# Will this change to a Trainium2 kernel pass its check?

The kernel runs 3 model parts in a row (fastc, vitl, phimoe) on the 8 cores of one Trainium2 chip. It is written with Tile and Bass and kept as a source tree under src/, which a build step joins into one file. The check builds it, runs it in the instruction-level simulator with the race detector on, and compares the outputs with a reference. The source before the change passes.

## The change

~~~diff
--- a/src/common/attention.py
+++ b/src/common/attention.py
@@ -7,18 +7,27 @@
     def __init__(self, k, tag, heads, queries, keys, scale, mix, bias, also):
         self.k, self.nc, self.f, self.also = k, k.nc, k.flags, also
         self.dup, self.bias = 2 // len(heads), bias
-        self.heads, self.keys, self.scale, self.mix = heads, keys, scale, mix
+        self.heads, self.scale, self.mix = heads, scale, mix
         self.bufs = {n: k.tile(f"{tag}_{n}") for n in names_of(keys)}
-        self.units = [(h, at) for at in range(0, queries, Q) for h in range(len(heads))]
-        self.n_t = keys // 256
-        one = keys % 1024 != 0
-        self.pieces = [(a, min(512, keys - a)) for a in range(0, keys, 512)] if one else [(0, keys)]
-        banks = [k.arena.banks(b, 1) for b in range(4)] if one else [k.arena.banks(b, 2) for b in (0, 2)]
-        self.slots, self.t_ring = banks, [k.arena.banks(b) for b in (4, 5)]
-        self.o, self.r = k.arena.banks(6), k.arena.banks(7)
+        self.shape(len(heads), queries, keys)
+        many = len(self.pieces) > 1
+        self.slots = [k.arena.banks(b, 1) for b in range(4)] if many else [k.arena.banks(b, 2) for b in (0, 2)]
+        self.t_ring, self.o, self.r = [k.arena.banks(b) for b in (4, 5)], k.arena.banks(6), k.arena.banks(7)
+    def shape(self, heads, queries, keys):
+        self.h, self.blocks = heads, keys // 128
+        self.pieces = [(a, min(512, keys - a)) for a in range(0, keys, 512)] if keys % 1024 else [(0, keys)]
+        self.units = [(h, at, size) for at, size in spans(queries) for h in range(heads)]
+        self.s, self.ts, self.vs, self.after_s, self.after_t, self.after_v = [], [], [], [], [], []
+        for u, (_, _, size) in enumerate(self.units):
+            per = 512 // size
+            self.s += [(u, qb, i) for qb in range(size // QB) for i in range(len(self.pieces))]
+            self.ts += [(u, b, min(b + per, self.blocks)) for b in range(0, self.blocks, per)]
+            self.vs += [(u, qb) for qb in range(size // QB)]
+            for after, items in ((self.after_s, self.s), (self.after_t, self.ts), (self.after_v, self.vs)):
+                after.append(len(items))
     def run(self):
         f, done = self.f, {}
-        keys, self.ns = order(self.ops(), 110)
+        keys, self.ns = order(self.ops(len(self.slots)), 110)
         f.enter(NAMES)
         with self.k.tc.tile_critical(name="attention", done=done):
             for kind, i in keys:
@@ -26,35 +35,34 @@
             tiles = [t for h in self.heads for t in h[:2]] + [*self.bufs.values(), *self.also]
             tiles += [self.k.tile("eye"), *self.slots, *self.t_ring, self.o, self.r]
             f.close(done, "attn_evac", tiles)
-    def ops(self):
-        out, n, np, nt = [], len(self.units), 2 * len(self.pieces), self.n_t
+    def ops(self, slots):
+        out, n, last_piece = [], len(self.units), len(self.pieces) - 1
         add = lambda *a: out.append(Op(*a))
-        for i in range(n * np):
-            width = self.pieces[i % len(self.pieces)][1]
-            combine = 190 if len(self.pieces) > 1 and i % len(self.pieces) == len(self.pieces) - 1 else 0
-            add("score", i, "pe", width * 0.52, 3, [("top", i - len(self.slots))])
-            add("top", i, "dve", 65 + width * 1.04 + combine, 1, [("score", i)])
-        for u in range(n):
-            add("row", u, "pe", 130, 1, [("top", u * np + np - 1), ("copy", u - 1), ("evac", self.turned(u) - 1)])
-            add("copy", u, "act", 380, 0, [("row", u)])
-            for j in range(nt):
-                t = u * nt + j
-                add("t", t, "pe", 270, 0, [("copy", u), ("exp", t - 2)])
-                add("exp", t, "act", 500, 1, [("t", t), ("values", 2 * (u - 2) + 1)])
-            for qb in range(2):
-                add("values", 2 * u + qb, "pe", self.keys // 128 * 35, 4, [("exp", u * nt + nt - 1), ("norm", u - 1)])
-            g, last = divmod(u, len(self.heads))
-            add("norm", u, "dve", 420, 0, [("values", 2 * u + 1), ("turn", g - 2)])
-            if last == len(self.heads) - 1:
-                add("turn", g, "pe", 130, 2, [("norm", u), ("evac", g - 1), ("copy", min(u + 2, n - 1))])
-                add("evac", g, "act", 280, 2, [("turn", g)])
+        for i, (_, _, piece) in enumerate(self.s):
+            width = self.pieces[piece][1]
+            add("score", i, "pe", width * 0.52, 3, [("top", i - slots)])
+            add("top", i, "dve", 65 + width * 1.04 + 190 * (0 < piece == last_piece), 1, [("score", i)])
+        for i, (u, b0, b1) in enumerate(self.ts):
+            size = self.units[u][2]
+            add("t", i, "pe", (b1 - b0) * size * 0.53, 0, [("copy", u), ("exp", i - 2)])
+            free = [("values", self.after_v[u - 2] - 1)] if u > 1 else []
+            add("exp", i, "act", 70 + (b1 - b0) * size * 0.84, 1, [("t", i), *free])
+        for i, (u, _) in enumerate(self.vs):
+            add("values", i, "pe", self.blocks * 35, 4, [("exp", self.after_t[u] - 1), ("norm", u - 1)])
+        for u, (_, _, size) in enumerate(self.units):
+            g, last = divmod(u, self.h)
+            add("row", u, "pe", size * 0.5, 1, [("top", self.after_s[u] - 1), ("copy", u - 1), ("evac", self.turned(u) - 1)])
+            add("copy", u, "act", 160 + size * 0.85, 0, [("row", u)])
+            add("norm", u, "dve", 280 + size * 0.5, 0, [("values", self.after_v[u] - 1), ("turn", g - 2)])
+            if last == self.h - 1:
+                add("turn", g, "pe", size * 0.5, 2, [("norm", u), ("evac", g - 1), ("copy", min(u + 2, n - 1))])
+                add("evac", g, "act", 160 + size * 0.85, 2, [("turn", g)])
         return out
     def turned(self, u):
-        return max(0, u - 2) // len(self.heads)
+        return max(0, u - 2) // self.h
     def score(self, count):
-        u, piece = divmod(count, 2 * len(self.pieces))
-        qb, i = divmod(piece, len(self.pieces))
-        (h, at), (start, width) = self.units[u], self.pieces[i]
+        u, qb, i = self.s[count]
+        (h, at, _), (start, width) = self.units[u], self.pieces[i]
         q, kk, _ = self.heads[h]
         slot = self.slots[count % len(self.slots)]
         self.f.wait(self.nc.tensor, "attn_reduced", count - len(self.slots) + 1)
@@ -64,10 +72,9 @@
         self.f.up("attn_scored", mm)
     def top(self, count):
         nc, many, part = self.nc, len(self.pieces) > 1, self.bufs.get("part")
-        u, piece = divmod(count, 2 * len(self.pieces))
-        qb, i = divmod(piece, len(self.pieces))
+        u, qb, i = self.s[count]
         slot, width = self.slots[count % len(self.slots)], self.pieces[i][1]
-        col = self.bufs["negmax"][:, 2 * u + qb : 2 * u + qb + 1]
+        col = self.neg(u, qb)
         self.f.wait(nc.vector, "attn_scored", count + 1)
         out = part[:, qb, i : i + 1] if many else col
         self.f.up("attn_reduced", nc.vector.tensor_reduce(out, slot[:, 0:width], AX.X, OP.max, negate=not many))
@@ -75,81 +82,85 @@
             self.f.wait(nc.vector, "attn_reduced", count + 1)
             red = nc.vector.tensor_reduce(col, part[:, qb, 0 : len(self.pieces)], AX.X, OP.max, negate=True)
             self.f.up("attn_topped", red)
+    def neg(self, u, qb):
+        col = self.after_v[u - 1] * (u > 0) + qb
+        return self.bufs["negmax"][:, col : col + 1]
     def row(self, u):
         nc = self.nc
         if len(self.pieces) > 1:
-            self.f.wait(nc.tensor, "attn_topped", 2 * u + 2)
+            self.f.wait(nc.tensor, "attn_topped", self.after_v[u])
         else:
-            self.f.wait(nc.tensor, "attn_reduced", 2 * u + 2)
+            self.f.wait(nc.tensor, "attn_reduced", self.after_v[u])
         self.f.wait(nc.tensor, "attn_row", u)
         self.f.wait(nc.tensor, "attn_evac", self.turned(u))
-        for qb in range(2):
-            neg = self.bufs["negmax"][:, 2 * u + qb : 2 * u + qb + 1]
-            mm = nc.tensor.matmul(self.r[0:1, qb * QB : qb * QB + QB], lhsT=neg, rhs=self.k.tile("eye")[:], start=True, stop=True)
+        for qb in range(self.units[u][2] // QB):
+            mm = nc.tensor.matmul(self.r[0:1, qb * QB : qb * QB + QB], lhsT=self.neg(u, qb), rhs=self.k.tile("eye")[:], start=True, stop=True)
         self.f.up("attn_rowed", mm)
     def copy(self, u):
-        nc, (h, at) = self.nc, self.units[u]
+        nc, (h, at, size) = self.nc, self.units[u]
         self.f.wait(nc.scalar, "attn_rowed", u + 1)
-        self.f.up("attn_row", nc.scalar.copy(self.heads[h][0][D : D + 1, at : at + Q], self.r[0:1, 0:Q]))
+        self.f.up("attn_row", nc.scalar.copy(self.heads[h][0][D : D + 1, at : at + size], self.r[0:1, 0:size]))
     def t(self, count):
-        nc, (u, j) = self.nc, divmod(count, self.n_t)
-        h, at = self.units[u]
+        nc, (u, b0, b1) = self.nc, self.ts[count]
+        h, at, size = self.units[u]
         q, kk, _ = self.heads[h]
         bank = self.t_ring[count % 2]
         self.f.wait(nc.tensor, "attn_row", u + 1)
         self.f.wait(nc.tensor, "attn_exp", count - 1)
-        for i in range(2):
-            b = 2 * j + i
-            mm = nc.tensor.matmul(bank[:, i * Q : i * Q + Q], lhsT=kk[:, b * 128 : b * 128 + 128], rhs=q[:, at : at + Q], start=True, stop=True)
+        for b in range(b0, b1):
+            out = bank[:, (b - b0) * size : (b - b0 + 1) * size]
+            mm = nc.tensor.matmul(out, lhsT=kk[:, b * 128 : b * 128 + 128], rhs=q[:, at : at + size], start=True, stop=True)
         self.f.up("attn_keyed", mm)
     def exp(self, count):
-        nc, (u, j) = self.nc, divmod(count, self.n_t)
-        bank, prob = self.t_ring[count % 2], self.bufs["prob"]
+        nc, (u, b0, b1) = self.nc, self.ts[count]
+        size = self.units[u][2]
         self.f.wait(nc.scalar, "attn_keyed", count + 1)
-        self.f.wait(nc.scalar, "attn_mixed", 2 * (u - 1))
-        out = prob[:, u % 2, 2 * j : 2 * j + 2, :]
-        act = nc.scalar.activation(out, bank[:].rearrange("p (b q) -> p b q", q=Q), ACT.Exp, scale=self.scale)
-        self.f.up("attn_exp", act)
+        self.f.wait(nc.scalar, "attn_mixed", self.after_v[u - 2] if u > 1 else 0)
+        src = self.t_ring[count % 2][:, 0 : (b1 - b0) * size].rearrange("p (b q) -> p b q", q=size)
+        out = self.bufs["prob"][:, u % 2, b0:b1, 0:size]
+        self.f.up("attn_exp", nc.scalar.activation(out, src, ACT.Exp, scale=self.scale))
     def values(self, count):
-        nc, (u, qb) = self.nc, divmod(count, 2)
-        h = self.units[u][0]
-        v, prob, blocks = self.heads[h][2], self.bufs["prob"], self.keys // 128
-        self.f.wait(nc.tensor, "attn_exp", (u + 1) * self.n_t)
+        nc, (u, qb) = self.nc, self.vs[count]
+        v, prob = self.heads[self.units[u][0]][2], self.bufs["prob"]
+        self.f.wait(nc.tensor, "attn_exp", self.after_t[u])
         self.f.wait(nc.tensor, "attn_norm", u)
         out = self.o[:, qb * (D + 1) : (qb + 1) * (D + 1)]
-        for b in range(blocks):
-            mm = nc.tensor.matmul(out, lhsT=prob[:, u % 2, b, qb * QB : qb * QB + QB], rhs=v(b), start=b == 0, stop=b == blocks - 1)
+        for b in range(self.blocks):
+            mm = nc.tensor.matmul(out, lhsT=prob[:, u % 2, b, qb * QB : qb * QB + QB], rhs=v(b), start=b == 0, stop=b == self.blocks - 1)
         self.f.up("attn_mixed", mm)
     def norm(self, u):
-        nc, (h, _) = self.nc, self.units[u]
-        g = u // len(self.heads)
-        rec, mixq = self.bufs["rec"], self.bufs["mixq"]
-        self.f.wait(nc.vector, "attn_mixed", 2 * u + 2)
+        nc, (h, _, size) = self.nc, self.units[u]
+        g, n = u // self.h, size // QB
+        rec, mixq = self.bufs["rec"][:, u % 2, 0:n], self.bufs["mixq"]
+        self.f.wait(nc.vector, "attn_mixed", self.after_v[u])
         self.f.wait(nc.vector, "attn_turned", g - 1)
-        o = self.o[:, 0 : 2 * (D + 1)].rearrange("p (b d) -> p b d", d=D + 1)
-        self.f.up("attn_rec", nc.vector.reciprocal(rec[:, u % 2, :], o[:, :, D : D + 1].rearrange("p b o -> p (b o)")))
+        o = self.o[:, 0 : n * (D + 1)].rearrange("p (b d) -> p b d", d=D + 1)
+        self.f.up("attn_rec", nc.vector.reciprocal(rec, o[:, :, D : D + 1].rearrange("p b o -> p (b o)")))
         self.f.wait(nc.vector, "attn_rec", u + 1)
-        shape = [128, 2, self.dup, D]
-        wide = rec[:, u % 2, :].unsqueeze(2).unsqueeze(3).to_broadcast(shape)
-        out = mixq[:, g % 2, :, h * D : h * D + D * self.dup].rearrange("p b (e d) -> p b e d", d=D)
+        shape = [128, n, self.dup, D]
+        wide = rec.unsqueeze(2).unsqueeze(3).to_broadcast(shape)
+        out = mixq[:, g % 2, 0:n, h * D : h * D + D * self.dup].rearrange("p b (e d) -> p b e d", d=D)
         self.f.up("attn_norm", nc.vector.tensor_tensor(out, o[:, :, 0:D].unsqueeze(2).to_broadcast(shape), wide, OP.mult))
     def turn(self, g):
         nc = self.nc
-        self.f.wait(nc.tensor, "attn_norm", (g + 1) * len(self.heads))
-        self.f.wait(nc.tensor, "attn_row", min((g + 1) * len(self.heads) + 2, len(self.units)))
+        self.f.wait(nc.tensor, "attn_norm", (g + 1) * self.h)
+        self.f.wait(nc.tensor, "attn_row", min((g + 1) * self.h + 2, len(self.units)))
         self.f.wait(nc.tensor, "attn_evac", g)
         out = self.r[:, 256:384].bitcast(BF16)
-        for qb in range(2):
+        for qb in range(self.units[g * self.h][2] // QB):
             mm = nc.tensor.transpose(out[:, qb * QB : qb * QB + QB], self.bufs["mixq"][:, g % 2, qb, :], self.k.tile("eye")[:])
         self.f.up("attn_turned", mm)
     def evac(self, g):
-        nc, at = self.nc, self.units[g * len(self.heads)][1]
+        nc, (_, at, size) = self.nc, self.units[g * self.h]
         self.f.wait(nc.scalar, "attn_turned", g + 1)
-        out = self.r[:, 256:384].bitcast(BF16)
-        self.f.up("attn_evac", nc.scalar.activation(self.mix(at), out[:, 0:Q], ACT.Identity, bias=self.bias))
-def plan(tag, units, keys, first, last):
+        out = self.r[:, 256:384].bitcast(BF16)[:, 0:size]
+        self.f.up("attn_evac", nc.scalar.activation(self.mix(at, size), out, ACT.Identity, bias=self.bias))
+def spans(queries):
+    cuts = [0, QB, *range(QB + Q, queries - QB + 1, Q), queries]
+    return [(a, b - a) for a, b in zip(cuts, cuts[1:])]
+def plan(tag, rows, keys, first, last):
     shapes = dict(
-        negmax=([128, 2 * units], BF16),
+        negmax=([128, rows // 128], BF16),
         part=([128, 2, 4], F32),
         prob=([128, 2, keys // 128, Q], BF16),
         mixq=([128, 2, 2, 2 * D], BF16),
--- a/src/fastc/attend.py
+++ b/src/fastc/attend.py
@@ -2,6 +2,6 @@
 from src.fastc import config as c
 def run(k):
     q, kk, v, nat = (k.tile(n) for n in ("q_aug", "k_aug", "v_ext", "mix_nat"))
-    mix = lambda at: nat[:, c.HALO + at : c.HALO + at + 256]
+    mix = lambda at, n: nat[:, c.HALO + at : c.HALO + at + n]
     Attention(k, "fa", [(q, kk, lambda b: v[:, b, :])], c.TOKENS, c.TOKENS, c.SCALE, mix, k.col("b_v"), [v, nat, k.columns["b_v"][0]]).run()
 
--- a/src/fastc/plan.py
+++ b/src/fastc/plan.py
@@ -60,7 +60,7 @@
     out += params.plan("early", c.EARLY, "start", "f1", "attn") + params.plan("late", c.LATE, "start", "f1", "f2")
     for tag, n, first, last in (("f1", c.WIN, "f1", "f1"), ("a", c.WIN, "qkv", "qkv"), ("c", c.WIN, "conv", "conv"), ("dw", c.OUT, "conv", "conv"), ("f2", c.OUT, "f2", "f2")):
         out += norm.plan(tag, c.CH, n, first, last)
-    out += attention.plan("fa", c.TOKENS // 256, c.TOKENS, "attn", "attn")
+    out += attention.plan("fa", c.TOKENS, c.TOKENS, "attn", "attn")
     for tag in ("rb", "ra"):
         out += norm.row_plan(tag, "leave", "v_in")
     return out
--- a/src/vitl/attend.py
+++ b/src/vitl/attend.py
@@ -3,5 +3,5 @@
 def run(k):
     v, mix, bias = k.tile("v_ext2"), k.tile("v_mix"), k.tile("vb_qkv")
     heads = [(k.tile(f"v_q{h}"), k.tile(f"v_k{h}"), lambda b, h=h: v[:, b, h, :]) for h in range(2)]
-    Attention(k, "va", heads, c.TOKENS, c.TOKENS, c.SCALE, lambda at: mix[:, at : at + 256], bias[:, 2:3], [v, mix, bias]).run()
+    Attention(k, "va", heads, c.TOKENS, c.TOKENS, c.SCALE, lambda at, n: mix[:, at : at + n], bias[:, 2:3], [v, mix, bias]).run()
 
--- a/src/vitl/plan.py
+++ b/src/vitl/plan.py
@@ -26,7 +26,7 @@
         Buf("y1_all0", [P, 8, c.HALF], BF16, "v_down", "p_out"),
         Buf("y1_all1", [P, 8, c.HALF], BF16, "v_down", "p_out"),
     ]
-    out += attention.plan("va", 2 * c.TOKENS // 256, c.TOKENS, "v_attn", "v_attn")
+    out += attention.plan("va", 2 * c.TOKENS, c.TOKENS, "v_attn", "v_attn")
     for h in range(2):
         out += [Buf(f"v_{n}{h}", [P, c.TOKENS], BF16, "leave", "v_attn") for n in "qk"]
     out += weight_bufs(c.W_O, "conv", "v_mix", BF16)
~~~

## Review

The change rewrites the unit shapes of src/common/attention.py so that the first and last query spans are smaller. This look is to find out how the present file defines the constants, the order of operations, the semaphore names and the tile plan.

~~~text
$ cat -n src/common/attention.py | sed -n '1,80p'
1	from src.common.arena import Buf
2	from src.common.listing import Op, order
3	from src.common.types import ACT, AX, BF16, F32, OP
4	D, Q, QB = 64, 256, 128
5	NAMES = ["attn_" + n for n in ("scored", "reduced", "topped", "rowed", "row", "keyed", "exp", "mixed", "rec", "norm", "turned", "evac")]
6	class Attention:
7	    def __init__(self, k, tag, heads, queries, keys, scale, mix, bias, also):
8	        self.k, self.nc, self.f, self.also = k, k.nc, k.flags, also
9	        self.dup, self.bias = 2 // len(heads), bias
10	        self.heads, self.keys, self.scale, self.mix = heads, keys, scale, mix
11	        self.bufs = {n: k.tile(f"{tag}_{n}") for n in names_of(keys)}
12	        self.units = [(h, at) for at in range(0, queries, Q) for h in range(len(heads))]
13	        self.n_t = keys // 256
14	        one = keys % 1024 != 0
15	        self.pieces = [(a, min(512, keys - a)) for a in range(0, keys, 512)] if one else [(0, keys)]
16	        banks = [k.arena.banks(b, 1) for b in range(4)] if one else [k.arena.banks(b, 2) for b in (0, 2)]
17	        self.slots, self.t_ring = banks, [k.arena.banks(b) for b in (4, 5)]
18	        self.o, self.r = k.arena.banks(6), k.arena.banks(7)
19	    def run(self):
20	        f, done = self.f, {}
21	        keys, self.ns = order(self.ops(), 110)
22	        f.enter(NAMES)
23	        with self.k.tc.tile_critical(name="attention", done=done):
24	            for kind, i in keys:
25	                getattr(self, kind)(i)
26	            tiles = [t for h in self.heads for t in h[:2]] + [*self.bufs.values(), *self.also]
27	            tiles += [self.k.tile("eye"), *self.slots, *self.t_ring, self.o, self.r]
28	            f.close(done, "attn_evac", tiles)
29	    def ops(self):
30	        out, n, np, nt = [], len(self.units), 2 * len(self.pieces), self.n_t
31	        add = lambda *a: out.append(Op(*a))
32	        for i in range(n * np):
33	            width = self.pieces[i % len(self.pieces)][1]
34	            combine = 190 if len(self.pieces) > 1 and i % len(self.pieces) == len(self.pieces) - 1 else 0
35	            add("score", i, "pe", width * 0.52, 3, [("top", i - len(self.slots))])
36	            add("top", i, "dve", 65 + width * 1.04 + combine, 1, [("score", i)])
37	        for u in range(n):
38	            add("row", u, "pe", 130, 1, [("top", u * np + np - 1), ("copy", u - 1), ("evac", self.turned(u) - 1)])
39	            add("copy", u, "act", 380, 0, [("row", u)])
40	            for j in range(nt):
41	                t = u * nt + j
42	                add("t", t, "pe", 270, 0, [("copy", u), ("exp", t - 2)])
43	                add("exp", t, "act", 500, 1, [("t", t), ("values", 2 * (u - 2) + 1)])
44	            for qb in range(2):
45	                add("values", 2 * u + qb, "pe", self.keys // 128 * 35, 4, [("exp", u * nt + nt - 1), ("norm", u - 1)])
46	            g, last = divmod(u, len(self.heads))
47	            add("norm", u, "dve", 420, 0, [("values", 2 * u + 1), ("turn", g - 2)])
48	            if last == len(self.heads) - 1:
49	                add("turn", g, "pe", 130, 2, [("norm", u), ("evac", g - 1), ("copy", min(u + 2, n - 1))])
50	                add("evac", g, "act", 280, 2, [("turn", g)])
51	        return out
52	    def turned(self, u):
53	        return max(0, u - 2) // len(self.heads)
54	    def score(self, count):
55	        u, piece = divmod(count, 2 * len(self.pieces))
56	        qb, i = divmod(piece, len(self.pieces))
57	        (h, at), (start, width) = self.units[u], self.pieces[i]
58	        q, kk, _ = self.heads[h]
59	        slot = self.slots[count % len(self.slots)]
60	        self.f.wait(self.nc.tensor, "attn_reduced", count - len(self.slots) + 1)
61	        for a in range(0, width, 512):
62	            w = min(512, width - a)
63	            mm = self.nc.tensor.matmul(slot[:, a : a + w], lhsT=q[:, at + qb * QB : at + qb * QB + QB], rhs=kk[:, start + a : start + a + w], start=True, stop=True)
64	        self.f.up("attn_scored", mm)
65	    def top(self, count):
66	        nc, many, part = self.nc, len(self.pieces) > 1, self.bufs.get("part")
67	        u, piece = divmod(count, 2 * len(self.pieces))
68	        qb, i = divmod(piece, len(self.pieces))
69	        slot, width = self.slots[count % len(self.slots)], self.pieces[i][1]
70	        col = self.bufs["negmax"][:, 2 * u + qb : 2 * u + qb + 1]
71	        self.f.wait(nc.vector, "attn_scored", count + 1)
72	        out = part[:, qb, i : i + 1] if many else col
73	        self.f.up("attn_reduced", nc.vector.tensor_reduce(out, slot[:, 0:width], AX.X, OP.max, negate=not many))
74	        if many and i == len(self.pieces) - 1:
75	            self.f.wait(nc.vector, "attn_reduced", count + 1)
76	            red = nc.vector.tensor_reduce(col, part[:, qb, 0 : len(self.pieces)], AX.X, OP.max, negate=True)
77	            self.f.up("attn_topped", red)
78	    def row(self, u):
79	        nc = self.nc
80	        if len(self.pieces) > 1:
~~~

The lines showed Q 256, QB 128, twelve semaphore names and the operations with their dependencies. This look is to find out how the remaining functions and the plan of buffers are written.

~~~text
$ cat -n src/common/attention.py | sed -n '78,157p'
78	    def row(self, u):
79	        nc = self.nc
80	        if len(self.pieces) > 1:
81	            self.f.wait(nc.tensor, "attn_topped", 2 * u + 2)
82	        else:
83	            self.f.wait(nc.tensor, "attn_reduced", 2 * u + 2)
84	        self.f.wait(nc.tensor, "attn_row", u)
85	        self.f.wait(nc.tensor, "attn_evac", self.turned(u))
86	        for qb in range(2):
87	            neg = self.bufs["negmax"][:, 2 * u + qb : 2 * u + qb + 1]
88	            mm = nc.tensor.matmul(self.r[0:1, qb * QB : qb * QB + QB], lhsT=neg, rhs=self.k.tile("eye")[:], start=True, stop=True)
89	        self.f.up("attn_rowed", mm)
90	    def copy(self, u):
91	        nc, (h, at) = self.nc, self.units[u]
92	        self.f.wait(nc.scalar, "attn_rowed", u + 1)
93	        self.f.up("attn_row", nc.scalar.copy(self.heads[h][0][D : D + 1, at : at + Q], self.r[0:1, 0:Q]))
94	    def t(self, count):
95	        nc, (u, j) = self.nc, divmod(count, self.n_t)
96	        h, at = self.units[u]
97	        q, kk, _ = self.heads[h]
98	        bank = self.t_ring[count % 2]
99	        self.f.wait(nc.tensor, "attn_row", u + 1)
100	        self.f.wait(nc.tensor, "attn_exp", count - 1)
101	        for i in range(2):
102	            b = 2 * j + i
103	            mm = nc.tensor.matmul(bank[:, i * Q : i * Q + Q], lhsT=kk[:, b * 128 : b * 128 + 128], rhs=q[:, at : at + Q], start=True, stop=True)
104	        self.f.up("attn_keyed", mm)
105	    def exp(self, count):
106	        nc, (u, j) = self.nc, divmod(count, self.n_t)
107	        bank, prob = self.t_ring[count % 2], self.bufs["prob"]
108	        self.f.wait(nc.scalar, "attn_keyed", count + 1)
109	        self.f.wait(nc.scalar, "attn_mixed", 2 * (u - 1))
110	        out = prob[:, u % 2, 2 * j : 2 * j + 2, :]
111	        act = nc.scalar.activation(out, bank[:].rearrange("p (b q) -> p b q", q=Q), ACT.Exp, scale=self.scale)
112	        self.f.up("attn_exp", act)
113	    def values(self, count):
114	        nc, (u, qb) = self.nc, divmod(count, 2)
115	        h = self.units[u][0]
116	        v, prob, blocks = self.heads[h][2], self.bufs["prob"], self.keys // 128
117	        self.f.wait(nc.tensor, "attn_exp", (u + 1) * self.n_t)
118	        self.f.wait(nc.tensor, "attn_norm", u)
119	        out = self.o[:, qb * (D + 1) : (qb + 1) * (D + 1)]
120	        for b in range(blocks):
121	            mm = nc.tensor.matmul(out, lhsT=prob[:, u % 2, b, qb * QB : qb * QB + QB], rhs=v(b), start=b == 0, stop=b == blocks - 1)
122	        self.f.up("attn_mixed", mm)
123	    def norm(self, u):
124	        nc, (h, _) = self.nc, self.units[u]
125	        g = u // len(self.heads)
126	        rec, mixq = self.bufs["rec"], self.bufs["mixq"]
127	        self.f.wait(nc.vector, "attn_mixed", 2 * u + 2)
128	        self.f.wait(nc.vector, "attn_turned", g - 1)
129	        o = self.o[:, 0 : 2 * (D + 1)].rearrange("p (b d) -> p b d", d=D + 1)
130	        self.f.up("attn_rec", nc.vector.reciprocal(rec[:, u % 2, :], o[:, :, D : D + 1].rearrange("p b o -> p (b o)")))
131	        self.f.wait(nc.vector, "attn_rec", u + 1)
132	        shape = [128, 2, self.dup, D]
133	        wide = rec[:, u % 2, :].unsqueeze(2).unsqueeze(3).to_broadcast(shape)
134	        out = mixq[:, g % 2, :, h * D : h * D + D * self.dup].rearrange("p b (e d) -> p b e d", d=D)
135	        self.f.up("attn_norm", nc.vector.tensor_tensor(out, o[:, :, 0:D].unsqueeze(2).to_broadcast(shape), wide, OP.mult))
136	    def turn(self, g):
137	        nc = self.nc
138	        self.f.wait(nc.tensor, "attn_norm", (g + 1) * len(self.heads))
139	        self.f.wait(nc.tensor, "attn_row", min((g + 1) * len(self.heads) + 2, len(self.units)))
140	        self.f.wait(nc.tensor, "attn_evac", g)
141	        out = self.r[:, 256:384].bitcast(BF16)
142	        for qb in range(2):
143	            mm = nc.tensor.transpose(out[:, qb * QB : qb * QB + QB], self.bufs["mixq"][:, g % 2, qb, :], self.k.tile("eye")[:])
144	        self.f.up("attn_turned", mm)
145	    def evac(self, g):
146	        nc, at = self.nc, self.units[g * len(self.heads)][1]
147	        self.f.wait(nc.scalar, "attn_turned", g + 1)
148	        out = self.r[:, 256:384].bitcast(BF16)
149	        self.f.up("attn_evac", nc.scalar.activation(self.mix(at), out[:, 0:Q], ACT.Identity, bias=self.bias))
150	def plan(tag, units, keys, first, last):
151	    shapes = dict(
152	        negmax=([128, 2 * units], BF16),
153	        part=([128, 2, 4], F32),
154	        prob=([128, 2, keys // 128, Q], BF16),
155	        mixq=([128, 2, 2, 2 * D], BF16),
156	        rec=([128, 2, 2], F32),
157	    )
~~~

The change hands its operations to order from src/common/listing.py, imported at line 2 of src/common/attention.py. This look is to find out how order treats dependencies that are negative or missing, and how it sorts operations on one engine.

~~~text
$ cat -n src/common/listing.py | sed -n '1,70p'
1	class Op:
2	    def __init__(self, kind, index, engine, ns, rank, after):
3	        self.key, self.engine, self.ns, self.rank, self.after = (kind, index), engine, ns, rank, after
4	def order(ops, hop):
5	    by_key = {op.key: op for op in ops}
6	    queues, end, free, out = {}, {}, {}, []
7	    for op in ops:
8	        queues.setdefault((op.engine, op.key[0]), []).append(op)
9	    def ready(op):
10	        at = free.get(op.engine, 0)
11	        for key in op.after:
12	            if key not in by_key:
13	                continue
14	            if key not in end:
15	                return None
16	            at = max(at, end[key] + (hop if by_key[key].engine != op.engine else 0))
17	        return at
18	    while len(out) < len(ops):
19	        heads = [(ready(q[0]), q[0].rank, q[0]) for q in queues.values() if q]
20	        heads = [h for h in heads if h[0] is not None]
21	        assert heads, "the operations wait for each other"
22	        start, _, op = min(heads, key=lambda h: (h[0], h[1]))
23	        end[op.key] = free[op.engine] = start + op.ns
24	        queues[(op.engine, op.key[0])].pop(0)
25	        out.append(op.key)
26	    return out, max(end.values())
~~~

The buffers and counts depend on TOKENS and the attention tiles of both models. This look is to find out where TOKENS is defined and who else uses Attention, attention.plan or the flag names attn_.

~~~text
$ grep -rnE 'TOKENS|HALO\b|Attention\(|attention\.|attn_|\bWIN\b' src
src/vitl/config.py:4:TOKENS, OWN = 1024, 128
src/vitl/plan.py:16:        Buf("v_mix", [P, c.TOKENS], BF16, "v_attn", "v_mix"),
src/vitl/plan.py:29:    out += attention.plan("va", 2 * c.TOKENS // 256, c.TOKENS, "v_attn", "v_attn")
src/vitl/plan.py:31:        out += [Buf(f"v_{n}{h}", [P, c.TOKENS], BF16, "leave", "v_attn") for n in "qk"]
src/vitl/attend.py:6:    Attention(k, "va", heads, c.TOKENS, c.TOKENS, c.SCALE, lambda at: mix[:, at : at + 256], bias[:, 2:3], [v, mix, bias]).run()
src/common/attention.py:5:NAMES = ["attn_" + n for n in ("scored", "reduced", "topped", "rowed", "row", "keyed", "exp", "mixed", "rec", "norm", "turned", "evac")]
src/common/attention.py:28:            f.close(done, "attn_evac", tiles)
src/common/attention.py:60:        self.f.wait(self.nc.tensor, "attn_reduced", count - len(self.slots) + 1)
src/common/attention.py:64:        self.f.up("attn_scored", mm)
src/common/attention.py:71:        self.f.wait(nc.vector, "attn_scored", count + 1)
src/common/attention.py:73:        self.f.up("attn_reduced", nc.vector.tensor_reduce(out, slot[:, 0:width], AX.X, OP.max, negate=not many))
src/common/attention.py:75:            self.f.wait(nc.vector, "attn_reduced", count + 1)
src/common/attention.py:77:            self.f.up("attn_topped", red)
src/common/attention.py:81:            self.f.wait(nc.tensor, "attn_topped", 2 * u + 2)
src/common/attention.py:83:            self.f.wait(nc.tensor, "attn_reduced", 2 * u + 2)
src/common/attention.py:84:        self.f.wait(nc.tensor, "attn_row", u)
src/common/attention.py:85:        self.f.wait(nc.tensor, "attn_evac", self.turned(u))
src/common/attention.py:89:        self.f.up("attn_rowed", mm)
src/common/attention.py:92:        self.f.wait(nc.scalar, "attn_rowed", u + 1)
src/common/attention.py:93:        self.f.up("attn_row", nc.scalar.copy(self.heads[h][0][D : D + 1, at : at + Q], self.r[0:1, 0:Q]))
src/common/attention.py:99:        self.f.wait(nc.tensor, "attn_row", u + 1)
src/common/attention.py:100:        self.f.wait(nc.tensor, "attn_exp", count - 1)
src/common/attention.py:104:        self.f.up("attn_keyed", mm)
src/common/attention.py:108:        self.f.wait(nc.scalar, "attn_keyed", count + 1)
src/common/attention.py:109:        self.f.wait(nc.scalar, "attn_mixed", 2 * (u - 1))
src/common/attention.py:112:        self.f.up("attn_exp", act)
src/common/attention.py:117:        self.f.wait(nc.tensor, "attn_exp", (u + 1) * self.n_t)
src/common/attention.py:118:        self.f.wait(nc.tensor, "attn_norm", u)
src/common/attention.py:122:        self.f.up("attn_mixed", mm)
src/common/attention.py:127:        self.f.wait(nc.vector, "attn_mixed", 2 * u + 2)
src/common/attention.py:128:        self.f.wait(nc.vector, "attn_turned", g - 1)
src/common/attention.py:130:        self.f.up("attn_rec", nc.vector.reciprocal(rec[:, u % 2, :], o[:, :, D : D + 1].rearrange("p b o -> p (b o)")))
src/common/attention.py:131:        self.f.wait(nc.vector, "attn_rec", u + 1)
src/common/attention.py:135:        self.f.up("attn_norm", nc.vector.tensor_tensor(out, o[:, :, 0:D].unsqueeze(2).to_broadcast(shape), wide, OP.mult))
src/common/attention.py:138:        self.f.wait(nc.tensor, "attn_norm", (g + 1) * len(self.heads))
src/common/attention.py:139:        self.f.wait(nc.tensor, "attn_row", min((g + 1) * len(self.heads) + 2, len(self.units)))
src/common/attention.py:140:        self.f.wait(nc.tensor, "attn_evac", g)
src/common/attention.py:144:        self.f.up("attn_turned", mm)
src/common/attention.py:147:        self.f.wait(nc.scalar, "attn_turned", g + 1)
src/common/attention.py:149:        self.f.up("attn_evac", nc.scalar.activation(self.mix(at), out[:, 0:Q], ACT.Identity, bias=self.bias))
(74 lines in all)
~~~

The 74-line list was cut before the fastc lines. In src/vitl, TOKENS is 1024, so keys is a multiple of 1024. This look is to find out what TOKENS is in src/fastc and who uses it.

~~~text
$ grep -rnE 'TOKENS|HALO|^WIN|, WIN|OUT\b.*=|Attention' src/fastc
src/fastc/mix.py:6:    h = 2 * c.HALO
src/fastc/config.py:4:TOKENS, A, B, HALO, TAPS = 1280, 32, 128, 4, 9
src/fastc/config.py:7:WIN_A, WIN_B = A + 2 * HALO, B + 2 * HALO
src/fastc/config.py:8:WIN = WIN_A + WIN_B
src/fastc/config.py:10:OUT = WIN - 2 * HALO
src/fastc/plan.py:30:        Buf("q_aug", [P, c.TOKENS], BF16, "f1", "attn"),
src/fastc/plan.py:31:        Buf("k_aug", [P, c.TOKENS], BF16, "f1", "attn"),
src/fastc/plan.py:63:    out += attention.plan("fa", c.TOKENS // 256, c.TOKENS, "attn", "attn")
src/fastc/conv.py:28:    edge, e = k.tile("edge"), c.HALO
src/fastc/conv.py:51:            nc.tensor.matmul(ps[:, 0 : c.OUT], lhsT=diag[:, j * c.CH + m, :], rhs=glu[:, m, j : j + c.OUT], start=j == 0, stop=j == c.TAPS - 1)
src/fastc/conv.py:65:        nc.vector.scalar_tensor_tensor(out[:, m, :], ps[:, 0 : c.OUT], k.col("b_pw2", m), x[:, m, c.HALO : c.HALO + c.OUT], OP.add, OP.add)
src/fastc/attend.py:1:from src.common.attention import Attention
src/fastc/attend.py:5:    mix = lambda at: nat[:, c.HALO + at : c.HALO + at + 256]
src/fastc/attend.py:6:    Attention(k, "fa", [(q, kk, lambda b: v[:, b, :])], c.TOKENS, c.TOKENS, c.SCALE, mix, k.col("b_v"), [v, nat, k.columns["b_v"][0]]).run()
src/fastc/load.py:8:    b = c.FIRST_B - c.HALO
src/fastc/load.py:9:    low = nc.s_assert_within(pid * c.A - ((pid + 7) // 8) * c.HALO, 0, c.TOKENS - c.HALO)
src/fastc/load.py:10:    high = nc.s_assert_within(pid * c.B + (c.FIRST_B + c.B) - (pid // 7) * c.HALO, 0, c.TOKENS - c.HALO)
src/fastc/qkv.py:23:    for at, src, n in ((0, c.HALO, c.A), (c.A, c.WIN_A + c.HALO, c.B)):
~~~

TOKENS is 1280 in src/fastc/config.py line 4, so fastc has three pieces and qb blocks 1, 2, 2, 2, 2, 1. This look is to find out where the flags object with enter, wait, up and close is defined.

~~~text
$ grep -rnE 'class Flags|def (enter|close|wait|up)\b|flags =|\.n_t\b|\.ns\b|self\.keys|\.units\b' src
src/vitl/mlp.py:4:def up(k, ring):
src/common/flags.py:1:class Flags:
src/common/flags.py:4:    def enter(self, names):
src/common/flags.py:9:    def up(self, name, inst):
src/common/flags.py:13:    def wait(self, engine, name, count):
src/common/flags.py:18:    def close(self, done, last, tiles):
src/common/arena.py:46:    def enter(self, stage):
src/common/listing.py:3:        self.key, self.engine, self.ns, self.rank, self.after = (kind, index), engine, ns, rank, after
src/common/listing.py:23:        end[op.key] = free[op.engine] = start + op.ns
src/common/attention.py:10:        self.heads, self.keys, self.scale, self.mix = heads, keys, scale, mix
src/common/attention.py:12:        self.units = [(h, at) for at in range(0, queries, Q) for h in range(len(heads))]
src/common/attention.py:13:        self.n_t = keys // 256
src/common/attention.py:21:        keys, self.ns = order(self.ops(), 110)
src/common/attention.py:30:        out, n, np, nt = [], len(self.units), 2 * len(self.pieces), self.n_t
src/common/attention.py:45:                add("values", 2 * u + qb, "pe", self.keys // 128 * 35, 4, [("exp", u * nt + nt - 1), ("norm", u - 1)])
src/common/attention.py:57:        (h, at), (start, width) = self.units[u], self.pieces[i]
src/common/attention.py:91:        nc, (h, at) = self.nc, self.units[u]
src/common/attention.py:95:        nc, (u, j) = self.nc, divmod(count, self.n_t)
src/common/attention.py:96:        h, at = self.units[u]
src/common/attention.py:106:        nc, (u, j) = self.nc, divmod(count, self.n_t)
src/common/attention.py:115:        h = self.units[u][0]
src/common/attention.py:116:        v, prob, blocks = self.heads[h][2], self.bufs["prob"], self.keys // 128
src/common/attention.py:117:        self.f.wait(nc.tensor, "attn_exp", (u + 1) * self.n_t)
src/common/attention.py:124:        nc, (h, _) = self.nc, self.units[u]
src/common/attention.py:139:        self.f.wait(nc.tensor, "attn_row", min((g + 1) * len(self.heads) + 2, len(self.units)))
src/common/attention.py:146:        nc, at = self.nc, self.units[g * len(self.heads)][1]
src/fastc/conv.py:9:    flags = np.ones((8, 2), np.float32)
~~~

The list showed that units, n_t and ns are used in src/common/attention.py and that the flags live in src/common/flags.py. This look is to find out how a wait counts, whether it is an equality or a lower bound, and what close does with the tiles.

~~~text
$ cat -n src/common/flags.py | sed -n '1,45p'
1	class Flags:
2	    def __init__(self, tc):
3	        self.tc, self.sems, self.counts, self.seen = tc, {}, {}, {}
4	    def enter(self, names):
5	        for name in names:
6	            if name not in self.sems:
7	                self.sems[name] = self.tc.alloc_semaphore(name)
8	        self.counts, self.seen = dict.fromkeys(names, 0), {}
9	    def up(self, name, inst):
10	        inst.then_inc(self.sems[name], 1)
11	        self.counts[name] += 1
12	        return self.counts[name]
13	    def wait(self, engine, name, count):
14	        key = (engine.engine, name)
15	        if count > self.seen.get(key, 0):
16	            engine.wait_ge(self.sems[name], count)
17	            self.seen[key] = count
18	    def close(self, done, last, tiles):
19	        for name, count in self.counts.items():
20	            if count:
21	                done[(self.sems[name], count)] = [t[:] for t in tiles] if name == last else []
~~~

flags.py showed lower-bound waits, skipped when the count is not above the one last recorded for that engine and name (0 at first). The end of the plan function in src/common/attention.py was not shown beyond line 157. This look is to find out how plan and names_of use the shapes and the keys argument.

~~~text
$ cat -n src/common/attention.py | sed -n '150,175p'
150	def plan(tag, units, keys, first, last):
151	    shapes = dict(
152	        negmax=([128, 2 * units], BF16),
153	        part=([128, 2, 4], F32),
154	        prob=([128, 2, keys // 128, Q], BF16),
155	        mixq=([128, 2, 2, 2 * D], BF16),
156	        rec=([128, 2, 2], F32),
157	    )
158	    return [Buf(f"{tag}_{n}", *shapes[n], first, last) for n in names_of(keys)]
159	def names_of(keys):
160	    return ["negmax", "prob", "mixq", "rec"] + ["part"] * (keys % 1024 != 0)
~~~

In fastc, the second unit now starts to rewrite part[:, 0] directly after the combining reduction of the first. This look is to find out which docs lines under programming-models settle a write after a read on one engine.

~~~text
$ grep -rnE 'WAR|anti-dep|one engine|own engine|same-engine|after-read|program order|itself' docs/trainium-docs/programming-models
(library or docs, not printed)
~~~

The grep pointed to docs/trainium-docs/programming-models/01-bass.md line 204, a numbered list of rules for semaphores, and to 02-tile.md line 118, where Tile leaves the instructions inside a critical section without waits among themselves, on a single engine too. This look is to find out whether the list in 01-bass.md covers a write after a read on one engine.

~~~text
$ cat -n docs/trainium-docs/programming-models/01-bass.md | sed -n '190,222p'
(library or docs, not printed)
~~~

Rule 4 in 01-bass.md says waits within one engine are often required without naming a kind of pair. The earlier grep pointed to docs/trainium-docs/programming-models/02-tile.md line 118 on critical sections. This look is to find out what the section page demands between instructions of one engine in the body and at done.

~~~text
$ cat -n docs/trainium-docs/programming-models/02-tile.md | sed -n '114,180p'
(library or docs, not printed)
~~~

The section page leaves it to the kernel to order the body's instructions among themselves by waits and drains; it does not name a write after a read on one engine. This look is to find out whether the text on reordering or draining in the docs says when a later write can overtake an earlier read.

~~~text
$ grep -rnE 'reorder|WAW|anti.?depend|relaxed ordering|strict ordering|STRICT_ORDERING' docs/trainium-docs
(library or docs, not printed)
~~~

The docs lines say the Vector queue is strictly first in, first out; they do not state the detector's rule for write after read. The tile part in fastc stays open: its first unit now has one query block, so part[:, 0] is rewritten right after the combining read. The remaining question is whether the check reports that pair.

## Verdict

1. The change makes the first and last spans 128 queries. fastc (TOKENS 1280, three pieces, four slots) gets units of 1, 2, 2, 2, 2, 1 query blocks; vitl (1024) gets one piece and no part tile.
2. Closed counts: after_t and after_v replace the products of u with 2 and with n_t in the waits, and after_s replaces u * np + np - 1 in ops; flags.py lines 13 to 17 use lower bounds. negmax columns are 10 and 16, within the planned rows // 128.
3. Closed PSUM: row waits for copy and evac, turn waits for the copies, values waits for norm, t waits for exp two back, as before. prob waits for the values of unit u - 2.
4. Closed order: the dependencies in ops match the waits, so listing.py gives an order without a cycle.
5. Open: part[:, qb, i]. Before, qb alternated, so between the combining reduction of qb 0 (line 76) and the next write of part[:, 0, 0] (line 73) Vector waited for the reductions of qb 1 (line 75). Now unit 0 has qb 0 alone and unit 1 begins with qb 0. top 3 waits for attn_scored 4; score 3 has a free fourth slot and needs no attn_topped. No semaphore orders the overwrite after the read.
6. Vector is a strict queue, but Tile puts no waits among the instructions inside a critical section, and the detector's rule was not found. A data race report is likely, with a pass as the alternative.

Forecast: data race.

## The check

~~~text
tile_stack_fastc_vitl_phimoe.py: 43 modules, 1551 lines
E   concourse.bass_interp.WorkerRaceCondition: Worker process crashed during simulation: 1 (exit code 1), 2 (exit code 1), 3 (exit code 1), 4 (exit code 1), 5 (exit code 1), 6 (exit code 1), 7 (exit code 1), 8 (exit code 1)
E   Worker 1 raised bass_rust.RaceCondition: Single-core race (core 0)
E   WRITE(fa_part_824) without proper synchronization with prior op READ(fa_part_824) which is DVE instruction #63, but this WRITE is only synchronized with DVE instructions through #62.
E   Prior Instruction I-848 : DVE TensorReduce wait:S[attn_reduced]>=3 out=[dt.bfloat16@fa_negmax_820_set:[[10, 128], [1, 1]]] in=[dt.float32@fa_part_824_set:[[8, 128], [1, 3]]] op=AluOpType.max axis=AxisListType.X negate=True  update:S[attn_topped]++1 layer=timed_kernel
E   Current Instruction I-852 : DVE TensorReduce wait:S[PE_88]>=226 out=[dt.float32@fa_part_824_set:[[8, 128], [1, 1]]] in=[dt.float32@bank3x1dt_float32_828_set:[[512, 128], [1, 512]]] op=AluOpType.max axis=AxisListType.X negate=False  update:S[attn_reduced]++1 layer=timed_kernel
E   Prior READ AP: PhysicalAccessPattern(ap=[[8, 128], [1, 3]], offset=0, dtype=dt.float32, dynamic_ap_info=None, memref='fa_part_824', memsetref='fa_part_824_set', shape_register=None, bass_ap=None)
E   Current WRITE AP: PhysicalAccessPattern(ap=[[8, 128], [1, 1]], offset=0, dtype=dt.float32, dynamic_ap_info=None, memref='fa_part_824', memsetref='fa_part_824_set', shape_register=None, bass_ap=None)
E   Shadow view of prior READ:552
E   Shadow view of current WRITE:547
E   Prior Instruction Traceback:
E     File "test_sim_stack_fastc_vitl_phimoe.py", line 1161, in test_tile_stack_fastc_vitl_phimoe
E       _rtest()
E     File "test_sim_stack_fastc_vitl_phimoe.py", line 867, in test_tile_stack_fastc_vitl_phimoe
E       _ret = tile_stack_fastc_vitl_phimoe_kernel(tc, ins, outs)
E     File "src/main.py:8, in tile_stack_fastc_vitl_phimoe_kernel
E       schedule__run(tc, ins, outs)
E     File "src/schedule.py:38, in schedule__run
E       schedule__fastc(k)
E     File "src/schedule.py:78, in schedule__fastc
E       fastc_attend__run(k)
E     File "src/fastc/attend.py:6, in fastc_attend__run
E       common_attention__Attention(k, "fa", [(q, kk, lambda b: v[:, b, :])], fastc_config__TOKENS, fastc_config__TOKENS, fastc_config__SCALE, mix, k.col("b_v"), [v, nat, k.columns["b_v"][0]]).run()
E     File "src/common/attention.py:34, in run
E       getattr(self, kind)(i)
E     File "src/common/attention.py:83, in top
E       red = nc.vector.tensor_reduce(col, part[:, qb, 0 : len(self.pieces)], common_types__AX.X, common_types__OP.max, negate=True)
E   Current Instruction Traceback:
E     File "test_sim_stack_fastc_vitl_phimoe.py", line 1161, in test_tile_stack_fastc_vitl_phimoe
E       _rtest()
E     File "test_sim_stack_fastc_vitl_phimoe.py", line 867, in test_tile_stack_fastc_vitl_phimoe
E       _ret = tile_stack_fastc_vitl_phimoe_kernel(tc, ins, outs)
E     File "src/main.py:8, in tile_stack_fastc_vitl_phimoe_kernel
E       schedule__run(tc, ins, outs)
E     File "src/schedule.py:38, in schedule__run
E       schedule__fastc(k)
E     File "src/schedule.py:78, in schedule__fastc
E       fastc_attend__run(k)
E     File "src/fastc/attend.py:6, in fastc_attend__run
E       common_attention__Attention(k, "fa", [(q, kk, lambda b: v[:, b, :])], fastc_config__TOKENS, fastc_config__TOKENS, fastc_config__SCALE, mix, k.col("b_v"), [v, nat, k.columns["b_v"][0]]).run()
E     File "src/common/attention.py:34, in run
...
E     File "src/common/attention.py:80, in top
E       self.f.up("attn_reduced", nc.vector.tensor_reduce(out, slot[:, 0:width], common_types__AX.X, common_types__OP.max, negate=not many))
E   caused by RuntimeError: in instruction I-852: OpDebugInfo(OpDebugInfoData { op_name: None, tensorizer_id: None, filename: Some("tile_stack_fastc_vitl_phimoe.py"), lineno: Some(370), bass_funcname: Some("common_attention__Attention.top"), kernel_name: Some("test_tile_stack_fastc_vitl_phimoe:timed_kernel"), 
E   (The other workers' errors are in this exception's `raised`, and on stderr.)
1 failed
~~~

## Finding the cause

The run reported a write of fa_part after an unordered read by DVE instruction 63, from lines 80 and 83 of src/common/attention.py. This look is to find out how the changed top and neg compute the part slot and the negmax column, so that the slot can alternate per query block.

~~~text
$ cat -n src/common/attention.py | sed -n '60,102p'
60	        return out
61	    def turned(self, u):
62	        return max(0, u - 2) // self.h
63	    def score(self, count):
64	        u, qb, i = self.s[count]
65	        (h, at, _), (start, width) = self.units[u], self.pieces[i]
66	        q, kk, _ = self.heads[h]
67	        slot = self.slots[count % len(self.slots)]
68	        self.f.wait(self.nc.tensor, "attn_reduced", count - len(self.slots) + 1)
69	        for a in range(0, width, 512):
70	            w = min(512, width - a)
71	            mm = self.nc.tensor.matmul(slot[:, a : a + w], lhsT=q[:, at + qb * QB : at + qb * QB + QB], rhs=kk[:, start + a : start + a + w], start=True, stop=True)
72	        self.f.up("attn_scored", mm)
73	    def top(self, count):
74	        nc, many, part = self.nc, len(self.pieces) > 1, self.bufs.get("part")
75	        u, qb, i = self.s[count]
76	        slot, width = self.slots[count % len(self.slots)], self.pieces[i][1]
77	        col = self.neg(u, qb)
78	        self.f.wait(nc.vector, "attn_scored", count + 1)
79	        out = part[:, qb, i : i + 1] if many else col
80	        self.f.up("attn_reduced", nc.vector.tensor_reduce(out, slot[:, 0:width], AX.X, OP.max, negate=not many))
81	        if many and i == len(self.pieces) - 1:
82	            self.f.wait(nc.vector, "attn_reduced", count + 1)
83	            red = nc.vector.tensor_reduce(col, part[:, qb, 0 : len(self.pieces)], AX.X, OP.max, negate=True)
84	            self.f.up("attn_topped", red)
85	    def neg(self, u, qb):
86	        col = self.after_v[u - 1] * (u > 0) + qb
87	        return self.bufs["negmax"][:, col : col + 1]
88	    def row(self, u):
89	        nc = self.nc
90	        if len(self.pieces) > 1:
91	            self.f.wait(nc.tensor, "attn_topped", self.after_v[u])
92	        else:
93	            self.f.wait(nc.tensor, "attn_reduced", self.after_v[u])
94	        self.f.wait(nc.tensor, "attn_row", u)
95	        self.f.wait(nc.tensor, "attn_evac", self.turned(u))
96	        for qb in range(self.units[u][2] // QB):
97	            mm = nc.tensor.matmul(self.r[0:1, qb * QB : qb * QB + QB], lhsT=self.neg(u, qb), rhs=self.k.tile("eye")[:], start=True, stop=True)
98	        self.f.up("attn_rowed", mm)
99	    def copy(self, u):
100	        nc, (h, at, size) = self.nc, self.units[u]
101	        self.f.wait(nc.scalar, "attn_rowed", u + 1)
102	        self.f.up("attn_row", nc.scalar.copy(self.heads[h][0][D : D + 1, at : at + size], self.r[0:1, 0:size]))
~~~

Lines 79 and 83 choose the half of part by qb alone, while self.s already numbers the query blocks in order, so count // len(self.pieces) is the block's number. The question for this run is whether alternating the two slots of part by that number restores the order that the detector found missing.

The detector names a write of fa_part by a DVE TensorReduce (line 80) not ordered after the read by DVE instruction 63 (line 83), with Vector synchronized only through instruction 62. The first span of 128 queries gives unit 0 the single block qb 0, and unit 1 begins with qb 0 again. The combining reduction of unit 0 reads part[:, 0, 0:3] after attn_reduced 3; the next top writes part[:, 0, 0:1] after a wait for attn_scored 4, and that score uses the free fourth bank; the printed instruction also waits for PE_88, and no wait before that write covers the read. Before the change each unit had two blocks, qb alternated, and the wait now at line 82 (then line 75) for the block between covered the read. The first span of 128 queries in spans sets it off.

~~~diff
--- a/src/common/attention.py
+++ b/src/common/attention.py
@@ -76,11 +76,12 @@
         slot, width = self.slots[count % len(self.slots)], self.pieces[i][1]
         col = self.neg(u, qb)
         self.f.wait(nc.vector, "attn_scored", count + 1)
-        out = part[:, qb, i : i + 1] if many else col
+        side = count // len(self.pieces) % 2
+        out = part[:, side, i : i + 1] if many else col
         self.f.up("attn_reduced", nc.vector.tensor_reduce(out, slot[:, 0:width], AX.X, OP.max, negate=not many))
         if many and i == len(self.pieces) - 1:
             self.f.wait(nc.vector, "attn_reduced", count + 1)
-            red = nc.vector.tensor_reduce(col, part[:, qb, 0 : len(self.pieces)], AX.X, OP.max, negate=True)
+            red = nc.vector.tensor_reduce(col, part[:, side, 0 : len(self.pieces)], AX.X, OP.max, negate=True)
             self.f.up("attn_topped", red)
     def neg(self, u, qb):
         col = self.after_v[u - 1] * (u > 0) + qb
~~~

The check will likely pass. Consecutive query blocks then use different slots of part, so a slot is rewritten only after Vector waited for the reductions of the block between, which were issued after the combining read. The shorter spans stay.

~~~text
tile_stack_fastc_vitl_phimoe.py: 43 modules, 1552 lines
Relative error of output 0 in the simulator: 3.906e-03
Relative error of output 1 in the simulator: 4.774e-03
Relative error of output 2 in the simulator: 5.991e-03
1 passed
~~~

The fix was run again with one part left out at a time (lines of the changed kernel):
- src/common/attention.py:79: needed; without it: E   NameError: name 'side' is not defined
- src/common/attention.py:83: needed; without it: E   concourse.bass_interp.WorkerRaceCondition: Worker process crashed during simulation: 1 (exit code 1), 2 (exit code 1), 3 (exit code 1), 4 (exit code 1), 5 (exit code 1), 6 (exit code 1), 7 (exit c

## Why

In src/common/attention.py, the new spans give fastc's first unit one query block, qb 0, and the second unit begins with qb 0 again. Both index part by qb, so the second unit's first reduction overwrites part[:, 0, 0:1], which the first unit's combining reduction has just read. Neither the attn_scored wait in top nor the printed PE_88 wait covers that read: the run reported a RaceCondition, a write of fa_part not synchronized with the read by DVE instruction 63. With the half chosen by count // len(self.pieces) % 2 for both the writes and the combining read, the check passed.

In fastc, the check passed where consecutive query blocks alternated between the halves of part, with a wait on attn_reduced for the block between, and failed where two consecutive blocks shared a half.

Read before the verdict: src/common/attention.py:1-80, src/common/attention.py:78-157, src/common/listing.py:1-70, src/common/flags.py:1-45, src/common/attention.py:150-175, docs/trainium-docs/programming-models/01-bass.md:190-222, docs/trainium-docs/programming-models/02-tile.md:114-180.
